# Will this change to a Trainium2 kernel pass its check?

The kernel runs 3 model parts in a row (retnet, hunyuan, clip) on the 8 cores of one Trainium2 chip. It is written with Tile and Bass and kept as a source tree under src/, which a build step joins into one file. The check builds it, runs it in the instruction-level simulator with the race detector on, and compares the outputs with a reference. The source before the change passes.

## The change

~~~diff
--- a/src/common/matmul.py
+++ b/src/common/matmul.py
@@ -1,9 +1,10 @@
 from src.common.names import ALU
-def product(nc, out, pairs, opens=True, closes=True, **how):
+def product(nc, out, pairs, opens=True, closes=True, beside=(), **how):
     pairs = list(pairs)
     for i, (lhsT, rhs) in enumerate(pairs):
         first, last = opens and i == 0, closes and i == len(pairs) - 1
         done = nc.tensor.matmul(out, lhsT, rhs, start=first, stop=last, **how)
+        next(iter(beside), None)
     return done
 def accumulate(nc, slots):
     for out, lhsT, rhs, opens, last in slots:
--- a/src/common/memory.py
+++ b/src/common/memory.py
@@ -84,7 +84,7 @@
 BANKS = {
     "retnet": {
         "v_ps": "076000", "g_ps": "543226", "qk_ps": "212613", "st_ps": "27175724", "mix_ps": "045341", "mixT_ps": "534660",
-        "o_ps": "175767", "x1_ps": "532323", "u_ps": "454545", "hidT_ps": "111113", "d_ps": 5 * "0267" + "6734",
+        "o_ps": "175767", "x1_ps": "532323", "u_ps": "454545", "hidT_ps": "111113", "d_ps": "0270" + 4 * "0267" + "6734",
         "sum_ps": "7",
     },
     "hunyuan": {
--- a/src/hunyuan/layer.py
+++ b/src/hunyuan/layer.py
@@ -13,14 +13,14 @@
     prepare_up, residual_rows, split_gate, up_first, up_second,
 )
 from src.hunyuan.loads import load_attention, load_cross, load_down, load_ffn
-from src.hunyuan.mod import finish_mod, share_mod2, share_mod345
+from src.hunyuan.mod import finish_mod, part_mod2, share_mod2, share_mod345
 from src.hunyuan.oproj import o_group, residual_base, turn_mix
 from src.hunyuan.plan import ORDER_ATTENTION, ORDER_CROSS, ORDER_HEADS, ORDER_OUTPUT
 from src.hunyuan.qkv import alloc_qkv_phase, ln_apply, ln_stats, qk_turn, qkv_matmul, qkv_norm, turn_tiles
 from src.hunyuan.vectors import setup_constants, turn_head_vectors, turn_vectors
 STEPS = {
     "t": turn_tiles, "s": ln_stats, "a": ln_apply, "q": qkv_matmul, "n": qkv_norm, "k": qk_turn, "h": turn_head_vectors,
-    "mod": lambda L, i=345: share_mod2(L) if i == 2 else share_mod345(L), "e": first_max,
+    "part": lambda L, _: part_mod2(L), "mod": lambda L, i=345: share_mod2(L) if i == 2 else share_mod345(L), "e": first_max,
     "E": exp_scores, "V": weigh_values, "M": score_max, "R": max_row, "X": share_mix,
     "w": lambda L, n: L.warm_pe(n), "memT": text_turn,
     "kv": text_kv, "kn": text_norm, "vec": turn_vectors, "f": finish_mod, "base": residual_base, "mix": turn_mix,
--- a/src/hunyuan/mod.py
+++ b/src/hunyuan/mod.py
@@ -20,14 +20,22 @@
     split(nc, L.sil, t[:])
 def natural_log(L):
     L.nc.scalar.preload_act_table_set("natural_log_exp_and_others")
-@scoped
-def mod_matvec(L, pieces, cols, part):
+def mod_matmuls(L, pieces, cols, part, at_once=None):
     nc, n = L.nc, len(cols)
     ps = L.bank("mod", [128, len(pieces) * n, 2])
     for k, rows in ((0, 128), (1, 48)):
-        accumulate(nc, [(ps[:, i * n + j, :], w[k][:, c], L.sil[0:rows, k, :], i + j + k == 0, k == 1)
-                        for i, w in enumerate(pieces) for j, c in enumerate(cols)])
+        slots = [(ps[:, i * n + j, :], w[k][:, c], L.sil[0:rows, k, :], i + j + k == 0, k == 1)
+                 for i, w in enumerate(pieces) for j, c in enumerate(cols)]
+        step = at_once if at_once and k == 0 else len(slots)
+        for at in range(0, len(slots), step):
+            accumulate(nc, slots[at:at + step])
+            if step < len(slots):
+                yield
     nc.vector.tensor_reduce(part, ps[:], AX.X, ALU.add)
+@scoped
+def mod_matvec(L, pieces, cols, part):
+    for _ in mod_matmuls(L, pieces, cols, part):
+        pass
 def mod_finish(L, every, dst, bias):
     nc = L.nc
     nc.vector.tensor_reduce(dst, every.rearrange("p r t -> p t r"), AX.X, ALU.add)
@@ -36,16 +44,20 @@
     L.m01 = L.tile("m01", [128, 8, 2 * KT])
     L.part01 = L.tile("part01", [128, 2 * KT])
     L.mod01 = L.tile("mod01", [128, 2 * KT])
-def share_mod01(L, block):
-    mod_matvec(L, L.wm01, [slice(t, D, KT) for t in range(KT)], L.part01[:])
+def matmuls_mod01(L):
+    return mod_matmuls(L, L.wm01, [slice(t, D, KT) for t in range(KT)], L.part01[:], at_once=2)
+def share_mod01(L, block, matmuls):
+    for _ in matmuls:
+        pass
     block.broadcast(L.m01[:], L.part01[:], "m01", repeat="R p t -> S p R t")
 def finish_mod01(L):
     mod_finish(L, L.m01[:], L.mod01[:], L.b01[:].rearrange("p i t -> p (i t)"))
     L.nc.vector.tensor_scalar(L.mod01[:, KT:], L.mod01[:, KT:], 1.0, None, ALU.add)
+def part_mod2(L):
+    L.part2 = L.tile("part2", [128, KT])
+    mod_matvec(L, L.wm2, COLS[0:KT], L.part2[:])
 def share_mod2(L):
-    part = L.tile("part2", [128, KT])
-    mod_matvec(L, L.wm2, COLS[0:KT], part[:])
-    L.block.broadcast(L.m2[:], part[:], "m2", repeat="R p t -> S p R t")
+    L.block.broadcast(L.m2[:], L.part2[:], "m2", repeat="R p t -> S p R t")
 def share_mod345(L):
     part = L.tile("part345", [128, 3 * KT])
     mod_matvec(L, L.wm345, COLS, part[:])
--- a/src/hunyuan/plan.py
+++ b/src/hunyuan/plan.py
@@ -1,5 +1,5 @@
 ORDER_HEADS = """
-t01 D s2 a2 q0 Y4 s3 a3 n0 q1 Y5 stores t23 h n1 q2 k0 s4 a4 n2 q3 k1 s5 a5 n3 t45 own mod2 q4 k2 n4 q5 k3 n5
+t01 D s2 a2 q0 Y4 s3 a3 n0 q1 Y5 stores t23 h n1 q2 k0 s4 a4 n2 q3 k1 s5 a5 n3 part2 t45 own mod2 q4 k2 n4 q5 k3 n5
 e10 k4 k5
 """
 ORDER_ATTENTION = """
--- a/src/retnet/config.py
+++ b/src/retnet/config.py
@@ -42,6 +42,7 @@
     def __init__(self, program, ins, out):
         super().__init__(program, "retnet", ins, out, AREA_OF, ROTATING, ("w_o", "w_up", "w_down"))
         self.bank = Banks(self.arena, "retnet")
+        self.beside = ()
         for name in TILES.split():
             setattr(self, name, {})
 
--- a/src/retnet/ffn.py
+++ b/src/retnet/ffn.py
@@ -18,7 +18,7 @@
     for g in range(D // DV):
         cols = slice(g * DV, (g + 1) * DV)
         ps = L.bank("d_ps", [P, DV])
-        product(L.nc, ps[:], [(L.hidT[b][:, j, :], L.wdn.row(j)[:, cols]) for j in range(NE)])
+        product(L.nc, ps[:], [(L.hidT[b][:, j, :], L.wdn.row(j)[:, cols]) for j in range(NE)], beside=L.beside)
         L.nc.scalar.copy(L.part[b][:, cols], ps[:])
     to_owners = dict(rearrange="R p (S n) -> S p R n", sizes={"n": CW})
     L.ffn_block.broadcast(L.recv[b][:], L.part[b][:], f"part{b}", read=SENT, **to_owners)
--- a/src/retnet/plan.py
+++ b/src/retnet/plan.py
@@ -13,6 +13,6 @@
 qk5 gate4 M4 rope5 O0 v5 V5 X0 O1 s5 fade5 g5 G5 X1
 """
 ORDER_LAST_MIX = "pv5 ln5 o2 gate5 r2 T5"
-FFN_FIRST, FFN_SECOND, FFN_THIRD = "O3 X2 U0 X3", "O4 t0 U1 X4 O5", "X5 D0 t1 U2 D1 t2 Y0 U3 D2 t3 Y1"
+FFN_FIRST, FFN_SECOND, FFN_THIRD = "O3 X2 U0 X3", "O4 t0 U1 X4 O5", "t1 U2 D1 t2 Y0 U3 D2 t3 Y1"
 FFN_LAST = ("U4", "D3 t4 Y2"), ("U5", "D4 t5 Y3")
 
--- a/src/schedule.py
+++ b/src/schedule.py
@@ -9,7 +9,7 @@
 from src.clip.start import first_norm_rows
 from src.clip.vectors import spread_first_vectors
 from src.hunyuan.config import Layer as Hunyuan, RUN
-from src.hunyuan.mod import finish_mod01, mod01_tiles, natural_log, share_mod01, silu_cond
+from src.hunyuan.mod import finish_mod01, matmuls_mod01, mod01_tiles, natural_log, share_mod01, silu_cond
 from src.hunyuan.qkv import alloc_heads, ln_apply, ln_stats
 from src.retnet.ffn import parts_sent, rows_sent, store_rows
 from src.retnet.plan import FFN_FIRST, FFN_LAST, FFN_SECOND, FFN_THIRD
@@ -37,8 +37,11 @@
     silu_cond(h)
     retnet.feed_forward(r, FFN_SECOND)
     retnet.open_rows(r)
-    share_mod01(h, r.ffn_block)
     alloc_heads(h)
+    r.beside = matmuls_mod01(h)
+    retnet.feed_forward(r, "X5 D0")
+    share_mod01(h, r.ffn_block, r.beside)
+    r.beside = ()
     retnet.feed_forward(r, FFN_THIRD)
     hunyuan.prepare(h)
     h.x = [rows(r.rows[b][:]) for b in sorted(r.rows)]
~~~

## Review

The change moves the mod01 matmuls of hunyuan into the down projection D0 of retnet and changes the d_ps bank string. Which order does src/schedule.py give to these steps, and what stands around them?

~~~text
$ cat -n src/schedule.py | sed -n '1,75p'
1	from src.clip import layer as clip
2	from src.clip import loads as clip_loads
3	from src.hunyuan import layer as hunyuan
4	from src.hunyuan import loads as hunyuan_loads
5	from src.retnet import layer as retnet
6	from src.common.handover import LeftOver, own_rows
7	from src.common.names import rows
8	from src.clip.config import CHUNKS, Layer as Clip
9	from src.clip.start import first_norm_rows
10	from src.clip.vectors import spread_first_vectors
11	from src.hunyuan.config import Layer as Hunyuan, RUN
12	from src.hunyuan.mod import finish_mod01, mod01_tiles, natural_log, share_mod01, silu_cond
13	from src.hunyuan.qkv import alloc_heads, ln_apply, ln_stats
14	from src.retnet.ffn import parts_sent, rows_sent, store_rows
15	from src.retnet.plan import FFN_FIRST, FFN_LAST, FFN_SECOND, FFN_THIRD
16	def run(program, ins, outs):
17	    with program.tc.manual_schedule():
18	        program.consts.make()
19	        r = retnet.start(program, ins["retnet"], outs[0])
20	        retnet.attention(r)
21	        h = Hunyuan(program, ins["hunyuan"], outs[1])
22	        hunyuan_loads.prefetch(h)
23	        retnet.last_mix(r)
24	        retnet_to_hunyuan(r, h)
25	        hunyuan.attention(h)
26	        hunyuan.output(h)
27	        hunyuan.cross(h)
28	        hunyuan.second_norm(h)
29	        c = Clip(program, ins["clip"], outs[2])
30	        hunyuan_to_clip(h, c)
31	        program.exchange.close()
32	def retnet_to_hunyuan(r, h):
33	    mod01_tiles(h)
34	    retnet.open_ffn(r, [h.m01], ["m01"])
35	    retnet.feed_forward(r, FFN_FIRST)
36	    hunyuan_loads.prefetch_qkv(h, [r.x1r[b] for b in (1, 2, 3)])
37	    silu_cond(h)
38	    retnet.feed_forward(r, FFN_SECOND)
39	    retnet.open_rows(r)
40	    share_mod01(h, r.ffn_block)
41	    alloc_heads(h)
42	    retnet.feed_forward(r, FFN_THIRD)
43	    hunyuan.prepare(h)
44	    h.x = [rows(r.rows[b][:]) for b in sorted(r.rows)]
45	    finish_mod01(h)
46	    h.neghalf = r.neghalf
47	    for tt, (up, down) in enumerate(FFN_LAST):
48	        retnet.feed_forward(r, up)
49	        ln_stats(h, tt)
50	        ln_apply(h, tt)
51	        retnet.feed_forward(r, down)
52	    natural_log(h)
53	    for b in (0, 1, 2):
54	        store_rows(r, b)
55	    def last_product(_):
56	        retnet.feed_forward(r, "D5")
57	    def last_rows(_, b):
58	        retnet.feed_forward(r, f"Y{b}")
59	    def last_stores(_):
60	        hunyuan_loads.load_mod2(h, r.recv[5])
61	        for b in (3, 4, 5):
62	            store_rows(r, b)
63	        hunyuan_loads.load_rest(h)
64	    def own(_):
65	        parts_sent(r)
66	        hunyuan.open_first(h)
67	        own_rows(h.block, h.own[:], r.ys[:], "own", RUN)
68	        rows_sent(r)
69	    hunyuan.heads(h, {"D": last_product, "Y": last_rows, "stores": last_stores, "own": own})
70	def hunyuan_to_clip(h, c):
71	    clip_loads.prefetch(c)
72	    tokens = clip.token_tiles(c, hunyuan.D)
73	    landing, slots = clip.early_exchanges(c)
74	    left = LeftOver(h.program, [o[:] for o in h.o], h.out)
75	    landing += [*c.tokens.values(), left.rows]
~~~

src/schedule.py lines 38 to 42 run FFN_SECOND, open_rows, share_mod01, alloc_heads, then FFN_THIRD, which starts with X5 D0; the change puts alloc_heads and X5 ahead of the mod01 matmuls. How are the areas of src/common/memory.py laid out?

~~~text
$ cat -n src/common/memory.py | sed -n '1,80p'
1	END = 212832
2	AREAS = {"fixed": (0, 512)}
3	def place(layer, on, **sizes):
4	    at = AREAS[on][0] if isinstance(on, str) else on
5	    for name, size in sizes.items():
6	        AREAS[name if "." in name else f"{layer}.{name}"] = at, size
7	        at += size
8	place("retnet", 512, keep=20960)
9	place("retnet", 21504, w_o=16384, w_up=16384, landing=49152, small=2112, sends=5728, xts=24672, proj=56320, cycle=8192, attn=12288)
10	place("retnet", "retnet.landing", own_rows=1344, ga8=704, xown=22528, xr=16384, cs=3072, gap=3072, zero=1024, squares=1024)
11	place("retnet", "retnet.landing", part=24576, rows=24576)
12	place("retnet", "retnet.xts", xT=12288, xall=12384)
13	place("retnet", "retnet.xts", w_down=12288)
14	place("retnet", "retnet.proj", **{"hunyuan.w_mod01": 11264}, x1=4096)
15	place("retnet", 160512, recv=24576, tail=24704)
16	place("retnet", "retnet.sends", y=3072)
17	place("hunyuan", "retnet.keep", w_o_a=16896, own=4096)
18	place("hunyuan", "retnet.w_o", heads=11264, memx=4096, gap=512, hT=16896)
19	place("hunyuan", "retnet.w_o", gathered=16896, part=5632)
20	place("hunyuan", "hunyuan.part", w_o_b=14080, spare=1792)
21	place("hunyuan", "hunyuan.w_mod01", xn=11264)
22	place("hunyuan", "retnet.rows", x=24576)
23	place("hunyuan", "retnet.xall", w_qkv=11616)
24	place("hunyuan", "retnet.small", work=24640, middle=16896, text=13824, kept_a=32800, kept_b=21248)
25	place("hunyuan", "hunyuan.work", lead=8288, pt=13824, mix=2112)
26	place("hunyuan", "retnet.w_down", w_mod2=8288)
27	place("hunyuan", "hunyuan.work", cross=24640)
28	place("hunyuan", "hunyuan.work", t4=7168, xb=10688, u3=4608)
29	place("hunyuan", "hunyuan.text", memT=4096, w_ckv=5632, early=1920, m01=1024)
30	place("hunyuan", "hunyuan.text", second=13824)
31	place("hunyuan", "retnet.landing", w_cq=30976, w_co_a=16896)
32	place("hunyuan", "hunyuan.middle", w_co_b=14080)
33	place("hunyuan", "hunyuan.w_o_a", w_up=16896)
34	place("hunyuan", "hunyuan.middle", w_mod345=16896)
35	place("hunyuan", "hunyuan.w_cq", w_down=16896, gate=5632, hid=9216, recv=16896)
36	place("hunyuan", "hunyuan.gate", part_b=5632)
37	place("hunyuan", 8192, part_c=5632)
38	place("clip", "hunyuan.own", tokens_a=2816, **{"hunyuan.o_a": 1280})
39	place("clip", "hunyuan.w_up", xn=7680)
40	place("clip", "hunyuan.w_up", late=15744, **{"hunyuan.o_b": 1152})
41	place("clip", "hunyuan.gathered", h0=6400, hid=6400, x=3200)
42	place("clip", "hunyuan.part", hm=6400, mix=2048, own=5120)
43	place("clip", "hunyuan.spare", cols=1792)
44	place("clip", "hunyuan.w_down", w_up=25600, w_down=25600, smask=10240, pt=4096, y=7680, other=7680, probs=8960)
45	place("clip", "hunyuan.text", recv=9600, temp=4224)
46	place("clip", "hunyuan.kept_a", w_qkv=20480, masks=2560, rows=960, tokens_bc=7680, yall=15360, ha=6400)
47	place("clip", "clip.tokens_bc", w_o=7680)
48	STAGES = {
49	    "retnet start": """
50	        fixed r.keep r.w_o r.w_up r.own_rows r.ga8 r.xown r.xr r.cs r.gap r.zero r.squares r.xT r.xall r.proj r.cycle r.attn""",
51	    "retnet attention": "fixed r.keep r.w_o r.w_up r.landing r.small r.sends r.w_down r.xall r.proj r.cycle r.attn",
52	    "retnet ffn": """
53	        fixed r.keep r.w_o r.w_up r.landing r.small r.sends r.w_down r.x1 r.recv r.tail
54	        h.w_mod01 h.w_qkv h.early h.m01""",
55	    "retnet rows": """
56	        fixed r.keep r.part r.rows r.small r.y r.w_down r.x1 r.recv r.tail
57	        h.m01 h.xn h.w_qkv h.heads h.hT h.early""",
58	    "hunyuan heads": """
59	        fixed h.hT h.own h.heads h.memx h.m01 h.xn h.x h.w_qkv h.early h.w_mod2 h.w_ckv h.kept_a h.kept_b""",
60	    "hunyuan attention": """
61	        fixed h.w_o_a h.own h.heads h.memx h.m01 h.w_o_b h.pt h.mix h.w_co_b h.memT h.w_ckv h.kept_a h.kept_b""",
62	    "hunyuan cross": "fixed h.w_o_a h.w_o_b h.w_cq h.w_co_a h.w_co_b h.cross h.second h.kept_a h.kept_b h.gathered",
63	    "hunyuan up": """
64	        fixed h.w_up h.gathered h.part h.w_down h.gate h.hid h.recv h.t4 h.xb h.u3 h.second h.kept_b
65	        c.tokens_a c.w_qkv c.masks c.rows c.tokens_bc c.cols c.other""",
66	    "hunyuan down": """
67	        fixed h.part_c h.o_a h.o_b h.part h.w_down h.part_b h.hid h.recv h.t4 h.second h.kept_b
68	        c.tokens_a c.w_qkv c.masks c.rows c.tokens_bc c.cols c.other""",
69	    "clip start": """
70	        fixed h.o_a h.o_b c.xn c.tokens_a c.h0 c.hid c.x c.hm c.mix c.own c.cols c.other c.w_qkv c.masks c.rows
71	        c.tokens_bc c.yall c.ha""",
72	    "clip": """
73	        fixed h.o_a h.o_b c.late c.h0 c.hid c.x c.hm c.mix c.own c.cols c.w_up c.w_down c.other c.smask c.pt c.probs
74	        c.y c.recv c.temp c.w_qkv c.masks c.rows c.w_o c.yall c.ha""",
75	}
76	def check(stage, names):
77	    full = {"r": "retnet", "h": "hunyuan", "c": "clip"}
78	    spans = [(*AREAS[".".join(full.get(part, part) for part in name.split("."))], name) for name in names.split()]
79	    spans.sort()
80	    for (at, size, name), (start, _, other) in zip(spans, [*spans[1:], (END, 0, "the end")]):
~~~

The lines of src/schedule.py alone do not show the bank layout. Which bank strings do the remaining lines of src/common/memory.py give to mod and d_ps?

~~~text
$ cat -n src/common/memory.py | sed -n '81,160p'
81	        assert at % 32 == 0 and at + size <= start, (stage, name, other)
82	for item in STAGES.items():
83	    check(*item)
84	BANKS = {
85	    "retnet": {
86	        "v_ps": "076000", "g_ps": "543226", "qk_ps": "212613", "st_ps": "27175724", "mix_ps": "045341", "mixT_ps": "534660",
87	        "o_ps": "175767", "x1_ps": "532323", "u_ps": "454545", "hidT_ps": "111113", "d_ps": 5 * "0267" + "6734",
88	        "sum_ps": "7",
89	    },
90	    "hunyuan": {
91	        "cond": "5", "mod": "673", "heads": "7", "tp": "012", "qk": "34", "vv": "56", "tq": "7", "first_max": "012345012015",
92	        "s": "01", "st": "24", "row": "7", "pv": "6", "warm": "6724", "memT": "01", "kv": "45", "kT": "6", "vectors": "6",
93	        "own": "12", "mixT": "3", "acc": "012", "cq": "01", "css": "2", "cs": "34730147", "ctp": "5", "cpv": "6", "m2T": "2",
94	        "co": "017", "mean": "3", "gate": "56", "var": "4", "bup": "7", "up": "012345", "x2": "67", "dn": "012345", "sum": "0",
95	    },
96	    "clip": {"t": "12", "mm": "345", "s": "67"},
97	}
~~~

src/common/memory.py lines 84 to 94 give mod the banks 6, 7 and 3, and retnet d_ps five times 0267, then 6734; with the string of the diff, the changed D0 takes 0, 2, 7, 0. Which area does src/hunyuan/config.py give to part01, part2 and the other tiles?

~~~text
$ cat -n src/hunyuan/config.py | sed -n '1,80p'
1	from src.common.arena import Banks
2	from src.common.matmul import warm
3	from src.common.names import EVERY
4	from src.common.program import Stages
5	T, D, H, E = 768, 1408, 16, 88
6	KT = D // 128
7	NT = T // 128
8	M_TXT, D_TXT = 256, 1024
9	HID = 6144 // 8
10	HT = HID // 128
11	SL = D // 8
12	OWN = T // 8
13	HALF = OWN // 2
14	RUN = 16
15	SCALE = 0.106600358
16	EPS = 1e-6
17	def input_shard_spec():
18	    cols, rows, vec = (None, EVERY), (EVERY, None), (EVERY,)
19	    return {
20	        "cond": cols, "w_mod": rows,
21	        "w_q": cols, "w_k": cols, "w_v": cols, "b_q": vec, "b_k": vec, "b_v": vec,
22	        "w_ck": cols, "w_cv": cols, "b_ck": vec, "b_cv": vec,
23	        "w_up": cols, "b_up": vec, "w_down": rows,
24	    }
25	AREA_OF = {
26	    "cond": "early", "b01": "early", "bqkv": "early", "sil": "early", "part01": "early",
27	    "hrows": "early", "m01": "m01", "mod01": "m01", "own": "own", "memx": "memx", "memT": "memT", "wckv": "w_ckv",
28	    "Kall": "kept_a", "Vall": "kept_a", "mixg": "kept_a", "kc": "kept_a", "vc": "kept_a", "x1T": "kept_a",
29	    "x1b": "kept_a", "mixT": "kept_a", "qT": "heads", "kT": "heads", "V": "heads", "hT": "hT",
30	    "qc": "second", "cT": "second", "x2rows": "second", "rall": "second", "x2tok": "second", "cAll": "gathered",
31	    "mix2": "cross", "x2b": "cross", "csq": "cross", "gate": "gate", "hid": "hid", "xb": "xb", "recv": "recv",
32	    "part_a": "part", "part_b": "part_b", "part_c": "part_c",
33	    "": "kept_b",
34	}
35	ROTATING = {
36	    "xh": ("xn", 4), "pt": ("pt", 3), "mix": ("mix", 2), "u": ("kept_a", 2), "p": ("cross", 2), "cpt": ("cross", 2),
37	    "q2": ("cross", 2), "u3": ("u3", 3), "t4": ("t4", 2),
38	    **{name: ("kept_b", 2) for name in ("sq", "rec", "cneg", "crec")}, "lnst": ("kept_b", 3), "z": ("kept_b", 3),
39	    **{name: ("kept_b", 4) for name in ("ss", "zn", "neg", "negb")},
40	}
41	PLACED = "w_o_a w_o_b w_mod01 w_mod2 w_mod345 w_qkv w_cq w_co_a w_co_b w_up w_down o_a o_b"
42	class Layer(Stages):
43	    def __init__(self, program, ins, out):
44	        super().__init__(program, "hunyuan", ins, out, AREA_OF, ROTATING, PLACED.split())
45	        self.bank = Banks(self.arena, "hunyuan")
46	    def warm_pe(self, n):
47	        warm(self.nc, self.bank("warm", [128, 512])[:], self.wide[:, 0:128], self.wide[:], n)
~~~

The diff shows that down passes beside to each product. How many products and matmuls does D0 in src/retnet/ffn.py hold?

~~~text
$ cat -n src/retnet/ffn.py | sed -n '1,70p'
1	from src.common.handover import rows_to_all, store
2	from src.common.matmul import add_up, product
3	from src.common.names import ACT, ALU, BF, CORES, P
4	from src.retnet.attn import turn_rows
5	from src.retnet.config import CW, D, DV, KD, NB, NE, NJ, SENT
6	def up_proj(L, b):
7	    L.u_ps[b] = L.bank("u_ps", [P, DV])
8	    x1 = lambda c, j: L.x1r[b][:, c, j * P:(j + 1) * P].bitcast(BF)
9	    pairs = [(x1(*divmod(k, NJ)), L.wup.row(k)) for k in range(KD)]
10	    product(L.nc, L.u_ps[b][:], pairs)
11	def gelu(L, b):
12	    L.hid[b] = L.scratch("hid", [P, DV], BF)
13	    L.nc.scalar.activation(L.hid[b][:], L.u_ps[b][:], ACT.Gelu_apprx_tanh, scale=L.rs2[b][:])
14	def turn_hid(L, b):
15	    L.hidT[b] = turn_rows(L, L.hid[b], "hidT")
16	def down_proj(L, b):
17	    L.part[b] = L.scratch("part", [P, D], BF)
18	    for g in range(D // DV):
19	        cols = slice(g * DV, (g + 1) * DV)
20	        ps = L.bank("d_ps", [P, DV])
21	        product(L.nc, ps[:], [(L.hidT[b][:, j, :], L.wdn.row(j)[:, cols]) for j in range(NE)])
22	        L.nc.scalar.copy(L.part[b][:, cols], ps[:])
23	    to_owners = dict(rearrange="R p (S n) -> S p R n", sizes={"n": CW})
24	    L.ffn_block.broadcast(L.recv[b][:], L.part[b][:], f"part{b}", read=SENT, **to_owners)
25	def parts_sent(L):
26	    L.ffn_block.wait_reads(SENT, NB, L.part.values())
27	def add_parts(L, b):
28	    nc, r = L.nc, L.recv[b]
29	    if b < NB - 2:
30	        t = L.scratch("total", [P, CORES // 2, CW])
31	        nc.vector.tensor_tensor(out=t[:], in0=r[:, 0:4, :], in1=r[:, 4:8, :], op=ALU.add)
32	        nc.vector.tensor_tensor(out=t[:, 0:2, :], in0=t[:, 0:2, :], in1=t[:, 2:4, :], op=ALU.add)
33	        nc.vector.tensor_tensor(out=t[:, 0, :], in0=t[:, 0, :], in1=t[:, 1, :], op=ALU.add)
34	        total = t[:, 0, :]
35	    else:
36	        ps = L.bank("sum_ps", [P, CW])
37	        add_up(nc, ps[:], L.ident, [r[:, i, :] for i in range(CORES)])
38	        total = ps[:]
39	    nc.vector.tensor_tensor(out=L.ys[:, b, :], in0=total, in1=L.x1[b][:], op=ALU.add)
40	def hand_rows(L, b):
41	    rows_to_all(L.rows_block, L.rows[b], L.ys[:, b, :], f"row{b}", read=SENT)
42	def rows_sent(L):
43	    L.rows_block.wait_reads(SENT, NB, [L.ys])
44	def store_rows(L, b):
45	    out = L.out[b * P:(b + 1) * P, :].rearrange("t (c d) -> t c d", c=CORES)
46	    store(L.program, L.nc.sync, out, L.rows[b][:])
~~~

src/schedule.py calls open_ffn and open_rows of src/retnet/layer.py. Which landings and slot names do they pass, and how is feed_forward run?

~~~text
$ cat -n src/retnet/layer.py | sed -n '1,80p'
1	from src.common.exchange import numbered
2	from src.common.names import BF, CORES, P, U16
3	from src.common.order import chain, run_words
4	from src.common.weights import Tiled, standing
5	from src.retnet.attn import fade_scores, norm_gate, norm_stats, scores, share_mix, turn_mix, values
6	from src.retnet.config import CW, EARLY, H, Layer, NB, NE, NJ, SENT
7	from src.retnet.ffn import add_parts, down_proj, gelu, hand_rows, turn_hid, up_proj
8	from src.retnet.loads import load_weights, start_tiles
9	from src.retnet.out import out_proj, residual, second_rms, send_x1
10	from src.retnet.plan import ORDER_ATTN, ORDER_FFN, ORDER_LAST_MIX
11	from src.retnet.proj import evac_g, evac_v, g_proj, qk_quarter, rope, v_proj
12	from src.retnet.startup import startup
13	from src.retnet.tables import later_factors, row_stats, setup_fade, setup_gap
14	STEPS = {
15	    "f": later_factors, "W": load_weights,
16	    **{f"q{q}": qk_quarter(n) for n, q in enumerate("abcd")}, "qk": chain(*map(qk_quarter, range(4))), "v": v_proj,
17	    "g": g_proj, "rope": rope, "V": evac_v, "G": evac_g, "s": scores, "fade": fade_scores, "pv": values,
18	    "ln": norm_stats, "gate": norm_gate, "M": chain(turn_mix, share_mix), "T": turn_mix, "m": share_mix,
19	    "o": out_proj, "r": residual, "O": chain(out_proj, residual), "X": send_x1,
20	    "U": chain(second_rms, up_proj, gelu), "t": turn_hid, "D": down_proj, "Y": chain(add_parts, hand_rows),
21	}
22	def start(program, ins, out):
23	    L = Layer(program, ins, out)
24	    L.wo = Tiled(ins["w_o"], standing("wo", L.areas["w_o"]), inner=NE)
25	    L.wup = Tiled(ins["w_up"], standing("wup", L.areas["w_up"]), inner=NJ)
26	    setup_gap(L)
27	    start_tiles(L)
28	    startup(L)
29	    L.stream.hold(L.nc.gpsimd, "v7")
30	    block = L.exchange.open_first([L.xall], "xT")
31	    L.stream.hold(L.nc.gpsimd, "q1")
32	    L.sent_xt = block.broadcast(L.xall[:], L.xown[:], "xT")
33	    row_stats(L)
34	    setup_fade(L)
35	    return L
36	def x1_landing(L, name, blocks):
37	    for b in blocks:
38	        L.x1r[b] = L.tile(name, [P, CORES, NJ * P + 2], U16)
39	    return [L.x1r[b] for b in blocks]
40	def attention(L):
41	    for b in range(NB):
42	        L.mr[b] = L.tile("mr", [P, H, NE, P], BF)
43	    landing = [*L.mr.values(), *x1_landing(L, "x1r", EARLY)]
44	    L.mix_block = L.exchange.open(landing, numbered(mix=NB, x1_=len(EARLY)), stream="mix")
45	    run_words(L, ORDER_ATTN, STEPS)
46	def last_mix(L):
47	    run_words(L, ORDER_LAST_MIX, STEPS)
48	def open_ffn(L, landing, slots):
49	    later = range(len(EARLY), NB)
50	    for b in range(NB):
51	        L.recv[b] = L.tile("recv", [P, CORES, CW], BF)
52	    landing = [*x1_landing(L, "x1r_late", later), *L.recv.values(), *landing]
53	    slots = [f"x1_{b}" for b in later] + numbered(part=NB) + [SENT] + slots
54	    L.ffn_block = L.exchange.open(landing, slots, stream="ffn")
55	    share_mix(L, NB - 1)
56	def open_rows(L):
57	    L.ys = L.tile("ys", [P, NB, CW], BF)
58	    for b in range(NB):
59	        L.rows[b] = L.tile("rows", [P, CORES, CW], BF)
60	    L.rows_block = L.exchange.open([*L.rows.values()], numbered(row=NB) + [SENT], stream="rows")
61	def feed_forward(L, order):
62	    run_words(L, order, STEPS)
~~~

Memory.py and config.py put part01 in area early and part2 in the default area kept_b; memory.py puts tail of retnet at 185088 and kept_b of hunyuan across it. Which retnet tiles lie in tail, and what are DV, NE and NB?

~~~text
$ cat -n src/retnet/config.py | sed -n '1,60p'
1	from src.common.arena import Banks
2	from src.common.names import CORES, EVERY, P
3	from src.common.program import Stages
4	T, D, H, DV = 768, 2048, 8, 512
5	NB = T // P
6	KD = D // P
7	CW = D // CORES
8	NJ = CW // P
9	NE = DV // P
10	EPS_RMS = 1e-6
11	EPS_LN = 1e-5
12	def input_shard_spec() -> dict[str, tuple]:
13	    return {
14	        "w_q": (None, EVERY),
15	        "w_k": (None, EVERY),
16	        "w_v": (None, EVERY),
17	        "w_g": (None, EVERY),
18	        "w_o": (None, EVERY),
19	        "w_up": (None, EVERY),
20	        "w_down": (EVERY, None),
21	        "g_m": (EVERY,),
22	        "log_decay": (EVERY,),
23	    }
24	FIRST = (0, 1, 2)
25	LATER = NB - len(FIRST)
26	LATER_W = LATER * (NJ * P + 2)
27	EARLY = (0, 1)
28	SENT = "sent"
29	AREA_OF = {
30	    "own_rows": "own_rows", "ga8": "ga8", "xown": "xown", "xr": "xr", "cos_rows": "cs", "sin_rows": "cs", "gap": "gap",
31	    "zero": "zero", "squares": "squares", "mr": "landing", "rows": "rows", "xT": "xT", "xall": "xall", "cosT": "proj",
32	    "sinT": "proj", "qk": "attn", "V": "attn", "recv": "recv", "x1r_late": "tail", "x1_late": "x1", "ys": "y", "": "keep",
33	}
34	ROTATING = {
35	    **{f"rope{i}": ("proj", 1) for i in range(4)}, "pT": ("cycle", 2), "mixg": ("cycle", 2), "sg": ("cycle", 3),
36	    **{name: ("small", 2) for name in ("bn", "mv", "ve", "negm", "rstd", "shift", "x1b", "ss2", "mse2", "rs2")},
37	    "x1junk": ("small", 1), "mixT": ("sends", 4), "x1s": ("sends", 3), "hid": ("tail", 2), "hidT": ("tail", 2),
38	    "part": ("part", NB), "total": ("tail", 1),
39	}
40	TILES = "qk_ps v_ps g_ps qk V sg st_ps pT mix_ps ln mixg mixT mr o_ps x1 x1b x1s x1r rs2 u_ps hid hidT part recv rows"
41	class Layer(Stages):
42	    def __init__(self, program, ins, out):
43	        super().__init__(program, "retnet", ins, out, AREA_OF, ROTATING, ("w_o", "w_up", "w_down"))
44	        self.bank = Banks(self.arena, "retnet")
45	        for name in TILES.split():
46	            setattr(self, name, {})
~~~

Line 60 of src/schedule.py passes recv[5] as seen to the loading of wm2. Which order does src/hunyuan/loads.py set for the mod weights?

~~~text
$ cat -n src/hunyuan/loads.py | sed -n '1,80p'
1	from src.common.names import BF
2	from src.common.stream import Gate, Load
3	from src.common.weights import Tiled, as_rows, on_every, row_of, standing
4	from src.hunyuan.config import D, D_TXT, E, KT, SL
5	def early_vectors(L):
6	    ins = L.ins
7	    L.cond = L.tile("cond", [1, SL], BF)
8	    L.b01 = L.tile("b01", [128, 2, KT], BF)
9	    L.bqkv = L.tile("bqkv", [128, 3 * SL], BF)
10	    L.hrows = L.tile("hrows", [20, E], BF)
11	    spread = [on_every(L.bqkv[:, i * SL:(i + 1) * SL], ins[n]) for i, n in enumerate(("b_q", "b_k", "b_v"))]
12	    heads = [(L.hrows[i:i + 1, :], row_of(ins[n])) for i, n in enumerate(("g_qn", "g_kn", "g_cqn", "g_ckn"))]
13	    heads.append((L.hrows[4:20, :], ins["b_cq"].rearrange("(h e) -> h e", e=E)))
14	    b01 = [(L.b01[:, i, :], ins["b_mod"][i * D:(i + 1) * D].rearrange("(p t) -> p t", t=KT)) for i in range(2)]
15	    return [
16	        Load("cond", [(L.cond[:], ins["cond"][:, :])], [L.cond[:]]),
17	        Load("b01", b01, [L.b01[:]]),
18	        Load("bqkv", spread, [L.bqkv[:]]),
19	        Load("bqkv", heads, [L.hrows[:]]),
20	    ]
21	def plan_wmod(L, key, c0, n, area, pieces=1):
22	    m = n // pieces
23	    src, out, plan, late = L.ins["w_mod"], [], [], []
24	    for i in range(pieces):
25	        wa, wb = (area.tile(n, [rows, m], BF) for n, rows in (("wma", 128), ("wmb", 48)))
26	        cols = slice(c0 + i * m, c0 + i * m + m)
27	        plan.append(Load(f"{key}{i}", [(wa[:], src[0:128, cols])], [wa[:]]))
28	        late.append(Load(f"{key}b", [(wb[:], src[128:176, cols])], [wb[:]]))
29	        out.append((wa, wb))
30	    return out, plan + late
31	def plan_mod01(L):
32	    L.wm01, plan = plan_wmod(L, "mod01_", 0, 22 * 128, L.areas["w_mod01"], pieces=2)
33	    return plan
34	def prefetch(L):
35	    cond, *vectors = early_vectors(L)
36	    L.stream.load("hunyuan", [cond, *plan_mod01(L), *vectors])
37	def prefetch_qkv(L, arrivals):
38	    L.wqkv = [Tiled(L.ins[n], standing("wqkv", L.areas["w_qkv"]), inner=KT) for n in ("w_q", "w_k", "w_v")]
39	    for w, arrived in zip(L.wqkv, arrivals):
40	        L.stream.later(w.loads("w_qkv"), seen=arrived)
41	def plan_text(L):
42	    L.memx = L.tile("memx", [128, 2, D_TXT], BF)
43	    L.wckv = L.tile("wckv", [128, 2, 8, SL], BF)
44	    weights = [(L.wckv[:, i, :, :], L.ins[n].rearrange("(p t) n -> p t n", t=8)) for i, n in enumerate(("w_ck", "w_cv"))]
45	    return [
46	        Load("text", [(L.memx[:], L.ins["mem"].rearrange("(t p) n -> p t n", p=128))], [L.memx[:]]),
47	        Load("text", weights, [L.wckv[:]]),
48	    ]
49	def late_vectors(L, key):
50	    ins = L.ins
51	    L.vrows = L.tile("vrows", [83, 128], BF)
52	    at, L.vcol, rows = 0, {}, []
53	    for name, lo in (("b_mod", 2 * D), ("b_o", 0), ("b_co", 0), ("b_down", 0), ("b_up", 0)):
54	        n = ins[name].shape[0] // 128 - lo // 128
55	        rows.append(as_rows(L.vrows, at, ins[name][lo:lo + 128 * n]))
56	        L.vcol[name] = at
57	        at += n
58	    L.bckv = L.tile("bckv", [128, 2 * SL], BF)
59	    spread = [on_every(L.bckv[:, i * SL:(i + 1) * SL], ins[n]) for i, n in enumerate(("b_ck", "b_cv"))]
60	    return [Load(key, rows, [L.vrows[:]]), Load(key, spread, [L.bckv[:]])]
61	def load_mod2(L, seen):
62	    L.wm2, plan = plan_wmod(L, "mod2_", 22 * 128, 11 * 128, L.areas["w_mod2"])
63	    L.stream.later(plan, seen=seen)
64	def load_rest(L):
65	    L.stream.load("hunyuan_rest", plan_text(L) + late_vectors(L, "vectors"))
66	def square(L, name, *areas, inner=1):
67	    return Tiled(L.ins[name], standing(name, *areas), per=2, inner=inner)
68	def load_attention(L):
69	    L.wo = square(L, "w_o", *3 * (L.areas["w_o_a"],), *3 * (L.areas["w_o_b"],), inner=KT)
70	    L.wcq = square(L, "w_cq", *6 * (L.areas["w_cq"],))
71	    L.wm345, mod = plan_wmod(L, "mod345_", 33 * 128, 33 * 128, L.areas["w_mod345"])
72	    chunks = L.wo.loads("w_o")
73	    L.stream.later(chunks[:3] + L.wcq.loads("w_cq") + mod + chunks[3:])
74	def load_cross(L):
75	    L.gate_co = L.stream.gate()
76	    L.wco = square(L, "w_co", *3 * (L.areas["w_co_a"],), *3 * (L.areas["w_co_b"],))
77	    L.stream.load("second", [Gate(L.gate_co), *L.wco.loads("w_co")])
78	def load_ffn(L):
79	    L.wup = Tiled(L.ins["w_up"], standing("w_up", *4 * (L.areas["w_up"],)), per=3)
80	    L.stream.later(L.wup.loads("w_up"), seen=L.Vall)
~~~

Bank 7 holds tq, heads and mod of hunyuan. Where do the qkv steps n3, t4 and t5 allocate banks and tiles?

~~~text
$ cat -n src/hunyuan/qkv.py | sed -n '1,80p'
1	from src.common.matmul import accumulate, product, turn
2	from src.common.names import ACT, ALU, BF, each
3	from src.common.norm import row_moments, rsqrt_ln, rsqrt_pow
4	from src.common.order import scoped
5	from src.hunyuan.attn import first_max
6	from src.hunyuan.config import D, E, EPS, KT, NT, SL, T
7	@scoped
8	def ln_stats(L, tt):
9	    nc = L.nc
10	    st = L.st[tt] = L.scratch("lnst", [128, 27])
11	    row_moments(nc, L.x[tt][:, 0:D], st[:], st[:, 24:26], chunks=4)
12	    if tt == NT - 1:
13	        rsqrt_ln(nc, st[:, 26:27], st[:, 25:26], 1.0, L.eps)
14	    else:
15	        nc.vector.tensor_scalar(st[:, 25:26], st[:, 25:26], EPS, None, ALU.add)
16	        rsqrt_pow(nc, st[:, 26:27], st[:, 25:26], L.neghalf[:])
17	@scoped
18	def ln_apply(L, tt):
19	    st = L.st[tt]
20	    L.xn[tt] = L.scratch("xh", [128, D], BF)
21	    L.nc.vector.tensor_scalar(L.xn[tt][:], L.x[tt][:, 0:D], st[:, 24:25], st[:, 26:27], ALU.subtract, ALU.mult)
22	@scoped
23	def turn_tiles(L, *tts):
24	    nc = L.nc
25	    xhs, t0, n = [L.xn[tt] for tt in tts], tts[0], len(tts)
26	    for g, act in ((0, False), (4, True), (8, False)):
27	        k = min(4, KT - g)
28	        tp = L.bank("tp", [128, 1024], BF)
29	        tpv = tp[:, 0:4 * 128 * n].rearrange("p (k c) -> p k c", c=128 * n)
30	        for kk in range(k):
31	            turn(nc, tpv[:, kk, :].rearrange("p (i c) -> p i c", i=n), [xh[:, g + kk::KT] for xh in xhs], L.ident)
32	        for kk in range(k):
33	            kt = g + kk
34	            dst = L.hT[:, kt, 128 * t0:128 * (t0 + n)]
35	            sc, sh = L.mod01[:, KT + kt:KT + kt + 1], L.mod01[:, kt:kt + 1]
36	            if act:
37	                nc.scalar.activation(dst, tpv[:, kk, :], ACT.Identity, bias=sh, scale=sc)
38	            else:
39	                nc.vector.tensor_scalar(dst, tpv[:, kk, :], sc, sh, ALU.mult, ALU.add)
40	@scoped
41	def qkv_matmul(L, tt):
42	    nc = L.nc
43	    qk, vv = L.bank("qk", [128, 2, SL]), L.bank("vv", [128, SL])
44	    for kt in range(KT):
45	        lhs = L.hT[:, kt, 128 * tt:128 * tt + 128]
46	        for i in range(2):
47	            accumulate(nc, [(qk[:, i, :], lhs, L.wqkv[i].row(kt), i == 0 and kt == 0, kt == KT - 1)])
48	        product(nc, vv[:], [(lhs, L.wqkv[2].row(kt))], opens=kt == 0, closes=kt == KT - 1)
49	    L.acc[tt] = qk, vv
50	@scoped
51	def qkv_norm(L, tt):
52	    nc = L.nc
53	    qk, vv = L.acc[tt]
54	    z = L.scratch("z", [128, 4, E])
55	    bias = L.bqkv[:].rearrange("p (a e) -> p a e", e=E)
56	    nc.vector.tensor_tensor(z[:], qk[:].rearrange("p a (h e) -> p (a h) e", e=E), bias[:, 0:4, :], ALU.add)
57	    nc.vector.tensor_tensor(L.V[:, tt, :, 0:E], vv[:].rearrange("p (a e) -> p a e", e=E), bias[:, 4:6, :], ALU.add)
58	    last = tt == NT - 1
59	    L.qn[tt] = rms_heads(L, z[:], L.scratch("zn", [128, 4, E], BF)[:], nc.vector if last else None, (lambda: first_max(L, 0, 0)) if last else None)
60	@scoped
61	def qk_turn(L, tt):
62	    nc, qn = L.nc, L.qn[tt]
63	    tq = L.bank("tq", [128, 4, 128], BF)
64	    turn(nc, tq, [qn[:, i, :] for i in range(4)], L.ident)
65	    cols = slice(128 * tt, 128 * tt + 128)
66	    nc.scalar.copy(L.qT[0:E, :, cols], tq[0:E, 0:2, :])
67	    nc.scalar.activation(L.kT[0:E, :, cols], tq[0:E, 2:4, :], ACT.Copy, scale=L.gk[:, 0:1])
68	def rms_heads(L, z, zn, engine=None, meanwhile=None):
69	    nc = L.nc
70	    rows, n = z.shape[0], z.shape[1]
71	    ss = L.scratch("ss", [128, 4])[0:rows, 0:n]
72	    for i in range(n):
73	        sq = L.scratch("sq", [128, E], BF)[0:rows, :]
74	        nc.scalar.activation(sq, z[:, i, :], ACT.Square, accum_out=ss[:, i:i + 1])
75	    rsqrt_ln(nc, ss, ss, 1.0 / E, L.eps)
76	    if meanwhile is not None:
77	        meanwhile()
78	    (engine or nc.gpsimd).tensor_tensor(zn, z, each(ss, E), ALU.mult)
79	    return zn
80	def alloc_heads(L):
~~~

part2 comes after D5 so the tail tiles hid, hidT and total have had their last use in order. Which areas does alloc_heads take and does it write anything early?

~~~text
$ cat -n src/hunyuan/qkv.py | sed -n '80,125p'
80	def alloc_heads(L):
81	    nc = L.nc
82	    L.qT = L.tile("qT", [128, 2, T], BF)
83	    L.kT = L.tile("kT", [128, 2, T], BF)
84	    L.V = L.tile("V", [128, NT, 2, E + 1], BF)
85	    nc.gpsimd.memset(L.qT[64:128, :, :], 0.0)
86	    nc.gpsimd.memset(L.kT[64:128, :, :], 0.0)
87	    nc.gpsimd.memset(L.kT[96:97, :, :], 1.0)
88	    nc.gpsimd.memset(L.V[:, :, :, E:E + 1], 1.0)
89	def alloc_qkv_phase(L):
90	    L.hT = L.tile("hT", [128, KT, T], BF)
91	    L.st, L.xn, L.acc, L.qn, L.kn, L.kz = {}, {}, {}, {}, {}, {}
~~~

NE is 4 and D over DV is 4, so D0 has 16 matmuls, while the generator yields 11 times for 22 slots. Which banks and sends do O5 and X5 of src/retnet/out.py use?

~~~text
$ cat -n src/retnet/out.py | sed -n '1,60p'
1	from src.common.matmul import product, turn
2	from src.common.names import ACT, ALU, AX, BF, F32, P, U16
3	from src.common.norm import mean_square, rsqrt_pow
4	from src.retnet.config import CW, D, EARLY, EPS_RMS, H, NE, NJ
5	def out_proj(L, b):
6	    L.o_ps[b] = L.bank("o_ps", [P, CW])
7	    product(L.nc, L.o_ps[b][:], [(L.mr[b][:, h, j, :], L.wo.row(h * NE + j)) for h in range(H) for j in range(NE)])
8	def residual(L, b):
9	    nc = L.nc
10	    L.x1b[b] = L.scratch("x1b", [P, CW], BF)
11	    nc.vector.tensor_tensor(out=L.x1b[b][:], in0=L.o_ps[b][:], in1=L.xs[:, b, :], op=ALU.add)
12	    L.x1[b] = L.tile("x1" if b in EARLY else "x1_late", [P, CW])
13	    nc.vector.tensor_tensor(out=L.x1[b][:], in0=L.o_ps[b][:], in1=L.xs[:, b, :], op=ALU.add)
14	    L.x1s[b] = L.scratch("x1s", [P, NJ * P + 2], U16)
15	    junk = L.scratch("x1junk", [P, CW], BF)
16	    nc.scalar.activation(junk[:], L.x1[b][:], ACT.Square, accum_out=L.x1s[b][:, NJ * P:].bitcast(F32))
17	def send_x1(L, b):
18	    nc = L.nc
19	    ps = L.bank("x1_ps", [P, NJ, P], BF)
20	    turn(nc, ps, [L.x1b[b][:, j::NJ] for j in range(NJ)], L.ident)
21	    nc.vector.tensor_tensor(
22	        out=L.x1s[b][:, 0:NJ * P].bitcast(BF).rearrange("p (j t) -> p j t", t=P), in0=ps[:],
23	        in1=L.gmT.unsqueeze(2).to_broadcast([P, NJ, P]), op=ALU.mult,
24	    )
25	    block = L.mix_block if b in EARLY else L.ffn_block
26	    block.broadcast(L.x1r[b][:], L.x1s[b][:], f"x1_{b}")
27	def second_rms(L, b):
28	    nc = L.nc
29	    ss, mse, L.rs2[b] = (L.scratch(n, [P, 1]) for n in ("ss2", "mse2", "rs2"))
30	    sums = L.x1r[b][:, :, NJ * P:].bitcast(F32).rearrange("p c o -> p (c o)")
31	    nc.vector.reduce_sum(out=ss[:], in_=sums, axis=AX.X)
32	    mean_square(nc, mse[:], ss[:], D, EPS_RMS)
33	    rsqrt_pow(nc, L.rs2[b][:], mse[:], L.neghalf[:])
~~~

The mod01 group keeps start on its first slot alone and is now interleaved with D0, whose starts in banks 2 and 7 fall between its matmuls. Which lines of docs/ describe start, pending zero and accumulation groups?

~~~text
$ grep -rnE 'start=True|zero region|pending.zero|accumulation group|start_tensor|zero_region' docs
(library or docs, not printed)
~~~

Docs memories/02-psum.md, lines 124 to 173: a start clears one bank only, so starts in banks 0, 2, 7 leave bank 6. Does the changed kernel pass the check?

## Verdict

1. The change spreads the mod01 matmuls over D0, puts alloc_heads and X5 ahead of the m01 broadcast, and computes part2 before t45.
2. Completeness: config.py gives D0 4 products of 4 matmuls, so 16 ticks. The generator has 22 slots in pairs, so 11 yields; tick 12 issues the k=1 slots and the reduce, before share_mod01 broadcasts.
3. PSUM: mod01 takes bank 6. D0 now takes 0, 2, 7, 0, and x1_ps 5 takes 3. A start clears its own bank only (psum page), so the open group keeps its sums. The string keeps 24 entries, so D1 to D5 keep their banks. Each bank 0 refill follows the scalar copy.
4. Memory: w_mod01 (135936 to 147200) touches neither part, heads nor x1. alloc_heads writes over w_o, after O5 in either order. part2 goes to kept_b, which overlaps tail, but D5 and Y3 are earlier.
5. part2 needs wm2, loaded in stores behind recv[5]; ahead of it stand row stores 0 to 2 and nothing that needs part2. Bank 7 holds tq of k1, read by scalar copies before.
6. m01, x1_5 and part0 have separate slots: src/schedule.py passes the name m01, layer.py of retnet names the others.
7. Open: the inner wait rules of a collective were not read. They weigh little. The kernel likely passes.

Forecast: passes.

## The check

~~~text
tile_stack_retnet_hunyuan_clip_b.py: 50 modules, 3030 lines
Relative error of output 0 in the simulator: 4.580e-03
Relative error of output 1 in the simulator: 5.367e-03
Relative error of output 2 in the simulator: 6.754e-03
1 passed
~~~

## What the pass rests on

The kernel passed, and safety seems to rest on the bank string that keeps D0 off bank 6, where the mod01 group stays open. Which lines of the Tile page say what happens when a tile at a given offset overlaps one that is still used later?

~~~text
$ grep -rnE 'offset=|overlap|waiting for tile slot|released' docs/trainium-docs/programming-models/02-tile.md
(library or docs, not printed)
~~~

The Tile page says that the first write of an offset tile waits until the earlier tile on its bytes has had its last use, so an overlap with an open group should block. Does returning D0 to the cycle 0267 stop the build, or surface otherwise?

The string "0270" for D0 in src/common/memory.py keeps its four d_ps tiles off bank 6. There the mod01 group, opened at tick 1 just after the first matmul of D0, stays live until tick 12, when the k=1 slots and the tensor_reduce are issued. With 0267 back, the third d_ps tile takes bank 6 after tick 8. Its first matmul waits for the last use of the mod tile, yet the remaining mod01 matmuls follow it on the tensor engine, so the two should wait on each other.

~~~diff
--- a/src/common/memory.py
+++ b/src/common/memory.py
@@ -84,7 +84,7 @@
 BANKS = {
     "retnet": {
         "v_ps": "076000", "g_ps": "543226", "qk_ps": "212613", "st_ps": "27175724", "mix_ps": "045341", "mixT_ps": "534660",
-        "o_ps": "175767", "x1_ps": "532323", "u_ps": "454545", "hidT_ps": "111113", "d_ps": "0270" + 4 * "0267" + "6734",
+        "o_ps": "175767", "x1_ps": "532323", "u_ps": "454545", "hidT_ps": "111113", "d_ps": 5 * "0267" + "6734",
         "sum_ps": "7",
     },
     "hunyuan": {
~~~

This should deadlock at the build: Tile's scheduler should report the matmul of D0 into bank 6, from product in src/common/matmul.py, waiting for the tile slot of the mod bank, before any simulation starts.

~~~text
tile_stack_retnet_hunyuan_clip_b.py: 50 modules, 3030 lines
E   concourse.bass_interp.DeadlockException: Deadlock detected!
E   Tile d_ps_272_1851 (needed by I-1852, InstMatmult from src/common/matmul.py:6) is waiting for a slot of tag 'offset=12288 bytes=2048 bufs=1 align_bytes=32' of pool 'banks' (bufs=1); all of that tag's slots are held by mod_270_1824.
E   If the tiles on a line above must be live at the same time, raise bufs= for their tag or give some of them another tag.
E   If tiles on the same bytes must be live at the same time, give one of them other bytes, for example with offset= or a larger ring window.
Core 0 deadlocked waiting for tile slot d_ps_272_1851 (space=PSUM, bytes=262144, tag=Some("offset=12288 bytes=2048 bufs=1 align_bytes=32_banks_98")) in I-1852
(cores stuck: [0]; every core's waits and its program are in check.log)
1 failed
~~~

## Why

In src/hunyuan/mod.py the mod tile takes bank 6 just after the first matmul of D0 and stays in use until tick 12 issues the k=1 slots and the tensor_reduce. The changed d_ps string in src/common/memory.py gives D0 banks 0, 2, 7 and 0, and the kernel passed. With only the old string restored, the third d_ps tile falls on bank 6 between mod01 matmuls; Tile's scheduler stopped the build, with a d_ps tile waiting for the slot at offset 12288 held by mod_270. The runs do not isolate the earlier alloc_heads and X5 or the move of part2. In these versions, D0 and mod01 built where D0 used bank 6 after the mod01 work or not at all, and failed where D0 claimed it between mod01 matmuls.

Read before the verdict: src/schedule.py:1-75, src/common/memory.py:1-80, src/common/memory.py:81-160, src/hunyuan/config.py:1-80, src/retnet/ffn.py:1-70, src/retnet/layer.py:1-80, src/retnet/config.py:1-60, src/hunyuan/loads.py:1-80, src/hunyuan/qkv.py:1-80, src/hunyuan/qkv.py:80-125, src/retnet/out.py:1-60.
